# Will this change to a Trainium2 kernel pass its check?

The kernel runs 3 model parts in a row (persimmon, moonl, qwen317) on the 8 cores of one Trainium2 chip. It is written with Tile and Bass and kept as a source tree under src/, which a build step joins into one file. The check builds it, runs it in the instruction-level simulator with the race detector on, and compares the outputs with a reference. The source before the change passes.

## The change

~~~diff
--- a/src/persimmon/attention.py
+++ b/src/persimmon/attention.py
@@ -101,7 +101,7 @@
                 if len(turned_p) > 1:
                     mix_next()
                 if i >= c.TILES - 2:
-                    warm.pe(ctx, 1, plan.w_o[0][:, 0, :], 0)
+                    warm.pe(ctx, 2, plan.w_o[0][:, 0, :], 0)
         while waiting or turned_p:
             if waiting:
                 turn_next()
~~~

## Review

The change raises the second argument of one warm.pe call in src/persimmon/attention.py from 1 to 2, under the condition i >= c.TILES - 2. Where is warm defined, and which other places in src call it?

~~~text
$ grep -rnE warm src
src/schedule.py:2:from src.common import exchange, warm
src/schedule.py:113:        warm.pe(ctx, 6, plan.w_o[:, 0, :512])
src/common/warm.py:5:    ps = Banks(ctx, "warm", [bank]).next([P, 512], F32)
src/persimmon/attention.py:2:from src.common import evac, order, softmax, turn, warm
src/persimmon/attention.py:53:        warm.pe(ctx, 20, plan.xs[0][:, :512])
src/persimmon/attention.py:104:                    warm.pe(ctx, 1, plan.w_o[0][:, 0, :], 0)
src/persimmon/attention.py:112:        warm.pe(ctx, 4, plan.w_o[0][:, 0, :])
~~~

The grep showed line 5 of src/common/warm.py, which takes a tile named warm, and calls at lines 53, 104 and 112 of src/persimmon/attention.py and line 113 of src/schedule.py. What does the second argument count, and which PSUM bank does the fourth name?

~~~text
$ cat -n src/common/warm.py | sed -n '1,40p'
1	from src.common.arena import Banks
2	from src.common.types import F32, P
3	BANK = 7
4	def pe(ctx, count, values, bank=BANK):
5	    ps = Banks(ctx, "warm", [bank]).next([P, 512], F32)
6	    for _ in range(count):
7	        ctx.nc.tensor.matmul(ps[:], ctx.const.ident[:], values, start=True, stop=True)
~~~

Which banks, tiles and engine orders surround the call at line 104?

~~~text
$ cat -n src/persimmon/attention.py | sed -n '1,80p'
1	from concourse import mybir
2	from src.common import evac, order, softmax, turn, warm
3	from src.common.arena import Banks
4	from src.common.types import BF, CORES, F32, P
5	from src.persimmon import config as c
6	from src.persimmon import heads, ln1, loads, qkv
7	BEHIND, AHEAD = 2, 2
8	def scores(ctx, plan, i, h, ring):
9	    nc, n = ctx.nc, 128 * (i + 1)
10	    s = ring.next([P, max(n, 512)], F32)
11	    for a in range(0, n, 512):
12	        b = min(a + 512, n)
13	        nc.tensor.matmul(s[:, a:b], plan.qT[:, h, 128 * i : 128 * i + 128], plan.kT[:, h // 2, a:b], start=True, stop=b < n)
14	    nc.tensor.matmul(s[:, n - 128 : n], ctx.const.ident[:], ctx.const.mask[:], start=False, stop=True)
15	    return s
16	def turn_p(ctx, i, p, ps_t):
17	    ps, pT = ps_t.next([P, c.TILES, P], BF), ctx.tile("pT", [P, c.TILES, P], BF)
18	    turn.blocks(ctx, ps, p, 0, i + 1)
19	    evac.copy(ctx, pT[:, : i + 1, :], ps[:, : i + 1, :], on="act")
20	    return pT
21	def mix(ctx, plan, i, heads, out):
22	    for k in range(i + 1):
23	        for h, pT in heads:
24	            lo = 64 * (h % 2)
25	            ctx.nc.tensor.matmul(out[lo : lo + 64, :], plan.v[:, k, 64 * h : 64 * h + 64], pT[:, k, :], start=k == 0, stop=k == i)
26	def run(ctx, plan, begin_next):
27	    nc = ctx.nc
28	    plan.qT, plan.kT = ctx.tile("qT", [P, c.MY_HEADS, c.TOKENS], BF), ctx.tile("kT", [P, c.PAIRS, c.TOKENS], BF)
29	    nc.vector.memset(plan.qT[:], 0.0)
30	    plan.v = ctx.tile("v", [P, c.TILES, c.MY_COLS], BF)
31	    plan.send = ctx.tile("mix_out", [P, CORES, c.PAIRS, c.TILES, 16], BF)
32	    plan.h = ctx.tile("h", [P, c.KT, c.TOKENS], BF)
33	    ps_qk, ps_v, ps_t, ps_m = (Banks(ctx, name, [bank]) for name, bank in (("qk", 0), ("v", 1), ("turn", 6), ("mix", 7)))
34	    one_bank, two_banks, ps_ln = Banks(ctx, "s", [2, 3, 4]), Banks(ctx, "s2", [2, 4]), Banks(ctx, "ln1", [5])
35	    early, waiting, turned_p, turned, normed = Banks(ctx, "ln1", [2, 3, 4, 5]), [], [], {}, {}
36	    def turn_next():
37	        i, h, p = waiting.pop(0)
38	        turned_p.append((i, h, turn_p(ctx, i, p, ps_t)))
39	    def mix_next():
40	        (i, h, first), (_, _, second) = turned_p.pop(0), turned_p.pop(0)
41	        out = ps_m.next([P, P], F32)
42	        mix(ctx, plan, i, ((h, first), (h + 1, second)), out)
43	        evac.copy(ctx, plan.send[:, :, h // 2, i, :], out[:].rearrange("p (s j) -> p s j", j=16), on="dve")
44	    def after_quarter(project, n):
45	        if n == 1:
46	            turned[project.i] = heads.norm_and_turn(ctx, plan, project.i, project.qk)
47	        if n == 3:
48	            evac.copy(ctx, plan.v[:, project.i, :], project.v[:, 0, :], on="act")
49	    with ctx.tc.manual_schedule(engines={mybir.EngineType.PE}):
50	        normed[0] = ln1.rows(ctx, plan, 0)
51	        for half, on in enumerate(("act", "dve")):
52	            ln1.transpose(ctx, plan, 0, normed[0], half, early, on)
53	        warm.pe(ctx, 20, plan.xs[0][:, :512])
54	        ln1.share_moments(ctx, plan)
55	        ctx.const.rest(ctx, ctx.trigger)
56	        small_pieces = heads.load_tables(ctx, plan, slice(1, c.TILES), plan.moments_arrived)
57	        heads.tables(ctx, plan, slice(0, 1))
58	        order.behind(ctx, ctx.const.widen_first(), plan.own_moments, "DVE takes the moments ahead of the vectors")
59	        ctx.stream.hold(plan.moments_arrived)
60	        loads.x(ctx, plan, (2, 3, 4, 5))
61	        ctx.stream.hold(small_pieces)
62	        loads.o(ctx, plan)
63	        loads.own_rows(ctx, plan, small_pieces)
64	        ctx.const.load_later(ctx)
65	        bias_ring = Banks(ctx, "bias", [6, 7])
66	        for i in range(AHEAD):
67	            project = qkv.Project(ctx, plan, i, ps_qk, ps_v)
68	            for n in range(4):
69	                if i == 0 and n % 2 == 0:
70	                    qkv.bias_rows(ctx, plan, bias_ring, n // 2)
71	                    qkv.scale_weights(ctx, plan, n // 2)
72	                project.quarter(n)
73	                if i:
74	                    after_quarter(project, n)
75	            normed[i + 1] = ln1.rows(ctx, plan, i + 1)
76	            if i == 0:
77	                for n in range(4):
78	                    after_quarter(project, n)
79	                heads.tables(ctx, plan, slice(1, c.TILES))
80	            for half, on in enumerate(("act", "dve")):
~~~

Which instructions stand before and after the warm calls at lines 104 and 112 of src/persimmon/attention.py, in the loop and in the drain that follows?

~~~text
$ cat -n src/persimmon/attention.py | sed -n '80,150p'
80	            for half, on in enumerate(("act", "dve")):
81	                ln1.transpose(ctx, plan, i + 1, normed[i + 1], half, early, on)
82	        normed[AHEAD + 1] = ln1.rows(ctx, plan, AHEAD + 1)
83	        for i in range(c.TILES):
84	            qkv.transpose(ctx, plan, i, turned[i], ps_t)
85	            project = qkv.Project(ctx, plan, i + AHEAD, ps_qk, ps_v) if i + AHEAD < c.TILES else None
86	            for h in range(c.MY_HEADS):
87	                n, ahead = 128 * (i + 1), i + AHEAD + 1
88	                s = scores(ctx, plan, i, h, one_bank if n <= 512 else two_banks)
89	                p, one = ctx.tile("p", [P, c.TOKENS], BF), ctx.tile("one", [P, 4], F32)
90	                softmax.rows(ctx, p[:, :n], s[:, :n], one, nc.vector)
91	                waiting.append((i, h, p))
92	                if len(waiting) > BEHIND:
93	                    turn_next()
94	                if project:
95	                    project.quarter(h)
96	                    after_quarter(project, h)
97	                if h < 2 and ahead < c.TILES:
98	                    ln1.transpose(ctx, plan, ahead, normed[ahead], h, ps_ln, "act")
99	                if h == 2 and ahead + 1 < c.TILES:
100	                    normed[ahead + 1] = ln1.rows(ctx, plan, ahead + 1)
101	                if len(turned_p) > 1:
102	                    mix_next()
103	                if i >= c.TILES - 2:
104	                    warm.pe(ctx, 1, plan.w_o[0][:, 0, :], 0)
105	        while waiting or turned_p:
106	            if waiting:
107	                turn_next()
108	            if len(turned_p) > 1:
109	                mix_next()
110	        for begin in begin_next:
111	            begin()
112	        warm.pe(ctx, 4, plan.w_o[0][:, 0, :])
~~~

Line 7 of warm.py issues count matmuls into one tile of the given bank, and line 104 uses bank 0, which line 33 also gives to ps_qk; line 85 builds no Project once i + AHEAD reaches c.TILES. warm.py imports Banks from src/common/arena.py. How does Banks.next place a tile?

~~~text
$ cat -n src/common/arena.py | sed -n '1,80p'
1	from contextlib import ExitStack
2	from src.common.places import PLACES, SBUF_KB
3	KB = 1024
4	BANK = 2 * KB
5	SIZE = {"bfloat16": 2, "float32": 4}
6	class Arena:
7	    def __init__(self, tc):
8	        self.stack, self.count, self.turns = ExitStack(), 0, {}
9	        self.sb = self.stack.enter_context(tc.sbuf_pool(name="arena", bufs=1))
10	        self.ps = self.stack.enter_context(tc.psum_pool(name="banks", bufs=1))
11	    def _tag(self, name):
12	        self.count += 1
13	        return f"{name}_{self.count}"
14	    def tile(self, name, shape, dtype):
15	        size, *slots = PLACES[name]
16	        turn = self.turns[name] = self.turns.get(name, -1) + 1
17	        offset, need = int(slots[turn % len(slots)] * KB), SIZE[dtype.name]
18	        for n in shape[1:]:
19	            need *= n
20	        assert need <= size * KB and offset + need <= SBUF_KB * KB and offset % 32 == 0, (name, need, size, offset)
21	        return self.sb.tile(shape, dtype, name=name, tag=self._tag(name), offset=offset)
22	    def bank(self, name, shape, dtype, bank):
23	        return self.ps.tile(shape, dtype, name=name, tag=self._tag(name), offset=bank * BANK)
24	    def close(self):
25	        self.stack.close()
26	class Banks:
27	    def __init__(self, ctx, name, banks):
28	        self.mem, self.name, self.banks, self.turn = ctx.mem, name, list(banks), 0
29	    def next(self, shape, dtype):
30	        bank = self.banks[self.turn % len(self.banks)]
31	        self.turn += 1
32	        return self.mem.bank(self.name, shape, dtype, bank)
~~~

The warm call at line 113 of src/schedule.py stands in the file that likely ties the layers together. What follows the attention run there?

~~~text
$ cat -n src/schedule.py | sed -n '1,80p'
1	from concourse import mybir
2	from src.common import exchange, warm
3	from src.common.arena import Banks
4	from src.common.types import ENGINES
5	from src.moonl import attention as m_attention
6	from src.moonl import down as m_down
7	from src.moonl import latent
8	from src.moonl import loads as m_loads
9	from src.moonl import oproj as m_oproj
10	from src.moonl import query
11	from src.moonl import up as m_up
12	from src.moonl.plan import Plan as Moonl
13	from src.persimmon import attention, down, heads, ln1, ln2, loads, oproj, up
14	from src.persimmon import config as p
15	from src.persimmon.plan import Plan as Persimmon
16	from src.qwen317 import attention as q_attention
17	from src.qwen317 import heads as q_heads
18	from src.qwen317 import loads as q_loads
19	from src.qwen317 import out, take
20	from src.qwen317.plan import Plan as Qwen
21	def persimmon(ctx, plan, after):
22	    loads.x(ctx, plan, (0,))
23	    loads.qkv(ctx, plan)
24	    loads.mine(ctx, plan)
25	    loads.x(ctx, plan, (1,))
26	    ctx.const.first(ctx)
27	    heads.load_tables(ctx, plan, slice(0, 1))
28	    loads.biases(ctx, plan)
29	    attention.run(ctx, plan, oproj.begin(ctx, plan))
30	    loads.up(ctx, plan)
31	    loads.down(ctx, plan)
32	    ctx.stage()
33	    ctx.const.later(ctx)
34	    oproj.run(ctx, plan)
35	    ctx.stage()
36	    ln2.run(ctx, plan)
37	    ctx.stream.hold(plan.hg_arrived)
38	    m_loads.q(ctx, after)
39	    up.run(ctx, plan)
40	    m_loads.lift(ctx, after)
41	    ctx.stage()
42	    m_loads.tables(ctx, after)
43	    q_loads.masks(ctx, later := Qwen())
44	    q_loads.tables(ctx, later)
45	    finish = down.run(ctx, plan, lambda a: moonl_begins(ctx, plan, after, a), lambda a: load_ahead(ctx, plan, after, a))
46	    ctx.stage()
47	    return finish, later
48	def load_ahead(ctx, before, plan, a):
49	    if a:
50	        ctx.stream.hold(before.sent[a])
51	        m_loads.o(ctx, plan, a - 1)
52	    if a == 1:
53	        m_loads.turn_lift(ctx, plan)
54	def moonl_begins(ctx, before, plan, a):
55	    plan.y0 = before.y
56	    if a < latent.CHUNKS:
57	        latent.squares(ctx, plan, a)
58	    if a == latent.CHUNKS - 1:
59	        latent.norm(ctx, plan)
60	def moonl(ctx, plan, after, finish_before):
61	    latent.turn_own(ctx, plan)
62	    latent.project(ctx, plan)
63	    with ctx.tc.manual_schedule(engines={mybir.EngineType.PE}):
64	        query.run(ctx, plan, lambda: latent.turn_all(ctx, plan))
65	        finish_before()
66	    ctx.stream.hold(plan.lat_arrived)
67	    keys = [q_loads.keys(ctx, quarter) for quarter in range(4)]
68	    m_loads.mlp(ctx, plan)
69	    q_loads.weights(ctx, after)
70	    m_attention.run(ctx, plan)
71	    m_attention.lift(ctx, plan)
72	    ctx.stage()
73	    m_oproj.run(ctx, plan)
74	    ctx.stage()
75	    ring = Banks(ctx, "kT", [2, 3])
76	    for quarter in (0, 1):
77	        q_loads.turn_keys(ctx, after, quarter, keys[quarter], ring)
78	    ctx.stage()
79	    q_loads.gain(ctx, after)
80	    ctx.stream.hold(plan.hg_arrived)
~~~

arena.py lines 26 to 32 take a new pool tile at a bank offset for each next, and schedule.py line 29 passes oproj.begin into attention.run. Which banks does src/persimmon/oproj.py set up in begin, behind the warm matmuls?

~~~text
$ cat -n src/persimmon/oproj.py | sed -n '1,60p'
1	from src.common import exchange
2	from src.common.arena import Banks
3	from src.common.pipeline import Pipeline
4	from src.common.types import BF, CORES, F32, P
5	from src.persimmon import config as c
6	def begin(ctx, plan):
7	    ring, plan.x1_ps = Banks(ctx, "x1_ps", [0, 1, 2, 3]), []
8	    return [lambda a=a, step=step: _begin(ctx, plan, ring, a, step) for a in range(4) for step in range(2)]
9	def _begin(ctx, plan, ring, a, step):
10	    n, cols = c.MY_TOKENS, slice(512 * a, 512 * a + 512)
11	    if step == 0:
12	        plan.x1_ps.append(ring.next([n, 512], F32))
13	        ctx.nc.tensor.matmul(plan.x1_ps[a][:], ctx.const.ones[32:33, :n], plan.rows[32:33, cols], start=True, stop=False)
14	    else:
15	        ctx.nc.tensor.matmul(plan.x1_ps[a][:], ctx.const.ident[:n, :n], plan.x[:, cols], start=False, stop=False)
16	def run(ctx, plan):
17	    n, got = c.MY_TOKENS, ctx.tile("mix_in", [P, CORES, c.PAIRS * c.MY_TOKENS], BF)
18	    exchange.scatter(ctx, "mix", got[:], plan.send[:].rearrange("p s a i j -> p s (a i j)"))
19	    with Pipeline(ctx, "oproj", ("full",)).section() as s:
20	        for a, y in enumerate(plan.x1_ps):
21	            for k in range(c.KT):
22	                mix = got[:, k // c.PAIRS, (k % c.PAIRS) * n : (k % c.PAIRS) * n + n]
23	                last = ctx.nc.tensor.matmul(y[:], mix, plan.w_o[a][:, k, :], start=False, stop=k == c.KT - 1)
24	            s.add("full", last)
25	            s.finish([y, plan.w_o[a]], "full")
26	        s.finish([got], "full")
~~~

The calls at lines 104 and 112 read plan.w_o[0], and line 62 of attention.py calls loads.o of src/persimmon/loads.py. How is w_o[0] allocated and loaded?

~~~text
$ cat -n src/persimmon/loads.py | sed -n '1,70p'
1	import concourse.bass as bass
2	from src.common import order
3	from src.common.stream import small
4	from src.common.types import BF, OWN, P
5	from src.persimmon import config as c
6	def x(ctx, plan, tiles):
7	    for i in tiles:
8	        plan.xs[i] = ctx.tile("x", [P, c.WIDTH], BF)
9	        ctx.stream.load(plan.xs[i], (plan.xs[i][:], ctx.ins["persimmon_x"][128 * i : 128 * i + 128, :]))
10	def mine(ctx, plan):
11	    pid = ctx.nc.scalar.partition_id()
12	    plan.x_mine = ctx.tile("x_mine", [P, c.WIDTH], BF)
13	    small(ctx, plan.x_mine[:], ctx.ins["persimmon_x"][bass.ds(c.moments_tile(pid) * P, P), :])
14	def own_rows(ctx, plan, behind):
15	    pid = ctx.nc.gpsimd.partition_id()
16	    plan.x = ctx.tile("x_own", [c.MY_TOKENS, c.WIDTH], BF)
17	    for i in range(c.TILES):
18	        dma = small(ctx, plan.x[OWN * i : OWN * i + OWN, :], ctx.ins["persimmon_x"][bass.ds(pid * OWN + 128 * i, OWN), :], "gpsimd")
19	        order.after(ctx, dma, behind, "what comes earlier goes first")
20	def qkv(ctx, plan):
21	    plan.w_in = []
22	    for names in ("qk", "v"):
23	        w = ctx.tile(f"w_{names}_in", [P, len(names), c.KT, c.MY_COLS], BF)
24	        ctx.stream.load(w, *((w[:, n], ctx.ins[f"persimmon_w_{name}"].rearrange("(p k) c -> p k c", p=P)) for n, name in enumerate(names)))
25	        plan.w_in.append(w)
26	def biases(ctx, plan):
27	    plan.rows = ctx.tile("rows", [96, c.WIDTH], BF)
28	    plan.b_qkv = ctx.tile("b_qkv", [1, 3, c.MY_COLS], BF)
29	    for n, name in enumerate("qkv"):
30	        small(ctx, plan.b_qkv[:, n, :], ctx.ins[f"persimmon_b_{name}"].unsqueeze(0), "gpsimd")
31	    small(ctx, plan.rows[32:33, :], ctx.ins["persimmon_b_o"].unsqueeze(0), "gpsimd")
32	    small(ctx, plan.rows[64:65, :], ctx.ins["persimmon_b_down"].unsqueeze(0), "gpsimd")
33	def columns(ctx, weight, name, shape, count, order):
34	    tiles = []
35	    for a in range(count):
36	        tile, width = ctx.tile(name, shape, BF), shape[-1]
37	        ctx.stream.rows(tile, ctx.ins[weight][:, width * a : width * a + width], order=order)
38	        tiles.append(tile)
39	    return tiles
40	def o(ctx, plan):
41	    plan.w_o = columns(ctx, "persimmon_w_o", "w_o", [P, c.KT, 512], 4, "(k p) c -> p k c")
42	def up(ctx, plan):
43	    plan.w_up = columns(ctx, "persimmon_w_up", "w_up", [P, c.KT, 512], 2, "(p k) c -> p k c")
44	def down(ctx, plan):
45	    plan.w_down = columns(ctx, "persimmon_w_down", "w_down", [P, c.HT, 512], 4, "(k p) c -> p k c")
~~~

oproj.py line 7 takes bank 0 to 3 for x1_ps. loads.py line 37 loads each w_o tile with ctx.stream.rows, and line 3 names src/common/stream.py. What does w_o[0] wait for?

~~~text
$ cat -n src/common/stream.py | sed -n '1,40p'
1	from concourse import mybir
2	from src.common.types import P
3	RING = 10
4	_SYNC = mybir.DependencyInfo(mybir.DependencyClass.Sync, mybir.DependencyReason.DATA)
5	class Stream:
6	    def __init__(self, ctx):
7	        self.ctx, self.behind, self.count = ctx, None, 0
8	        self.ring = [ctx.tc.alloc_semaphore(f"stream_{n}") for n in range(RING)]
9	    def hold(self, wait):
10	        self.behind = wait
11	    def load(self, tile, *pieces):
12	        tc, sem = self.ctx.tc, self.ring[self.count % RING]
13	        self.count += 1
14	        with tc.tile_critical(name=f"load_{self.count}", done={(sem, 16 * len(pieces)): [tile]}) as section:
15	            for out, in_ in pieces:
16	                self.ctx.nc.sync.dma_start(out=out, in_=in_).then_inc(sem, 16)
17	        if self.behind is not None:
18	            tc.add_manual_dep(section, self.behind.ins.name, _SYNC, reason="the exchange has the DMA engines")
19	    def rows(self, tile, weight, step=None, order="(p k) c -> p k c", view=None):
20	        source, view = weight.rearrange(order, p=P), tile if view is None else view
21	        count = source.shape[1]
22	        step = step or count
23	        self.load(tile, *((view[:, k : k + step, :], source[:, k : k + step, :]) for k in range(0, count, step)))
24	def small(ctx, out, in_, queue="scalar"):
25	    return getattr(ctx.nc, queue).dma_start(out=out, in_=in_)
~~~

Line 103 of attention.py compares i with c.TILES - 2. What are TILES, MY_HEADS and the related sizes in src/persimmon/config.py?

~~~text
$ grep -rnE = src/persimmon/config.py
2:TOKENS, WIDTH, HEADS, HEAD, HIDDEN = 768, 2048, 32, 64, 8192
3:ROT = 16
4:EPS = 1e-5
5:SCALE = 0.125
6:TILES = TOKENS // 128
7:KT = WIDTH // 128
8:MY_HEADS = HEADS // CORES
9:PAIRS = MY_HEADS // 2
10:MY_COLS = MY_HEADS * HEAD
11:MY_TOKENS = TILES * OWN
12:MY_HIDDEN = HIDDEN // CORES
13:HT = MY_HIDDEN // 128
14:EIGHT = ("core_a", "core_b", "hbm")
15:SHARDS = {
~~~

The extra matmul writes bank 0 again without a read between. What do the docs say of release of a tile?

~~~text
$ grep -rnE 'same engine|in program order|manual_schedule|overlap.*(pool|tile)|PSUM.*(race|overwrit)' docs
(library or docs, not printed)
~~~

The grep pointed to docs/trainium-docs/programming-models/02-tile.md line 48 on overlapping offset tiles. Which earlier accesses does a tile's first write wait for?

~~~text
$ cat -n docs/trainium-docs/programming-models/02-tile.md | sed -n '40,62p'
(library or docs, not printed)
~~~

The open hazards are bank 0 sharing, w_o[0] arrival and overwrite, semaphore counts and PE order.

## Verdict

1. The change adds one matmul to each warm.pe call at attention.py line 104. TILES is 768 // 128 = 6, so the calls run for i = 4 and 5.
2. Bank 0: attention.py line 85 builds the last Project at i = 3. The warm tile is one tile per call (warm.py line 5), and by 02-tile.md line 48 its first write waits for the last use of any tile that was written to the same place before it. The extra write follows on the PE. x1_ps[0] (oproj.py lines 7 to 13) opens after line 105's drain with start=True, so no accumulation is lost.
3. w_o[0]: the added read follows a read of the same operand, behind the same done value of stream.py line 14. oproj.py line 23 reads the tile later, so its bytes stay live longer anyway.
4. Counts: warm.py marks no semaphore.
5. Blocking: PE order is manual; the added matmul needs nothing its predecessor lacked.
6. The weightiest risk is a shifted schedule on other engines. A shift likely costs time only; this one is not closed by a read of the scheduler. The change should pass.

Forecast: passes.

## The check

~~~text
tile_stack_persimmon_moonl_qwen317.py: 45 modules, 1609 lines
Relative error of output 0 in the simulator: 3.826e-03
Relative error of output 1 in the simulator: 5.262e-03
Relative error of output 2 in the simulator: 5.652e-03
1 passed
~~~

## What the pass rests on

The check passed with relative errors 3.826e-03, 5.262e-03 and 5.652e-03 for outputs 0 to 2. Safety in bank 0 rests on line 103, which starts the warm calls after the last Project. Does the kernel fail when the warm calls begin one tile earlier, at i = 3?

Line 103 of attention.py keeps the warm tiles off bank 0 until the last Project has ended, since line 85 builds none for i = 4 or 5. With i = 3 admitted, a warm tile follows quarter(0) while the qk tile in bank 0 still needs quarter(1) and the reads of heads.py. Its first matmul has to wait for that last use, yet the manual PE order puts quarter(1) behind it. The kernel should fail as a cycle at the build.

~~~diff
--- a/src/persimmon/attention.py
+++ b/src/persimmon/attention.py
@@ -100,7 +100,7 @@
                     normed[ahead + 1] = ln1.rows(ctx, plan, ahead + 1)
                 if len(turned_p) > 1:
                     mix_next()
-                if i >= c.TILES - 2:
+                if i >= c.TILES - 3:
                     warm.pe(ctx, 2, plan.w_o[0][:, 0, :], 0)
         while waiting or turned_p:
             if waiting:
~~~

The build should stop with a deadlock from Tile's scheduler on the PE: the warm tile at i = 3, h = 0 likely waits for the release of the qk tile in bank 0. The 8 cores should never run.

~~~text
tile_stack_persimmon_moonl_qwen317.py: 45 modules, 1609 lines
E   concourse.bass_interp.DeadlockException: Deadlock detected!
E   Tile w_down_1458 (needed by I-5003, InstRemoteWaitInc from src/common/stream.py:14) is waiting for a slot of tag 'w_down_266' of pool 'arena' (bufs=1); live tiles on the bytes of that tag's free slots: w_qkv_366.
E   Tile w_down_1463 (needed by I-5008, InstRemoteWaitInc from src/common/stream.py:14) is waiting for a slot of tag 'w_down_267' of pool 'arena' (bufs=1); live tiles on the bytes of that tag's free slots: w_qkv_366.
E   Tile w_down_1468 (needed by I-5013, InstRemoteWaitInc from src/common/stream.py:14) is waiting for a slot of tag 'w_down_268' of pool 'arena' (bufs=1); live tiles on the bytes of that tag's free slots: w_qkv_366.
E   Tile w_down_1473 (needed by I-5018, InstRemoteWaitInc from src/common/stream.py:14) is waiting for a slot of tag 'w_down_269' of pool 'arena' (bufs=1); live tiles on the bytes of that tag's free slots: bias_346.
E   Tile warm_1047 (needed by I-1048, InstMatmult from src/common/warm.py:7) is waiting for a slot of tag 'warm_174' of pool 'banks' (bufs=1); live tiles on the bytes of that tag's free slots: qk_1022.
E   If tiles on the same bytes must be live at the same time, give one of them other bytes, for example with offset= or a larger ring window.
Core 0 deadlocked waiting for tile slot w_down_1458 (space=SB, bytes=1048576, tag=Some("w_down_266_arena_95")) in I-5003
Core 0 deadlocked waiting for tile slot w_down_1463 (space=SB, bytes=1048576, tag=Some("w_down_267_arena_95")) in I-5008
Core 0 deadlocked waiting for tile slot w_down_1468 (space=SB, bytes=1048576, tag=Some("w_down_268_arena_95")) in I-5013
Core 0 deadlocked waiting for tile slot w_down_1473 (space=SB, bytes=1048576, tag=Some("w_down_269_arena_95")) in I-5018
Core 0 deadlocked waiting for tile slot warm_1047 (space=PSUM, bytes=262144, tag=Some("warm_174_banks_98")) in I-1048
(cores stuck: [0]; every core's waits and its program are in check.log)
1 failed
~~~

## Why

The change adds a second matmul to each warm.pe call at line 104 of src/persimmon/attention.py. It writes the same bank 0 tile (warm.py line 5) and reads the same slice of plan.w_o[0] as the first. Line 103 admits these calls for i = 4 and 5, where line 85 builds no Project; this kernel passed. With i = 3 admitted, Tile's scheduler reported a deadlock: warm_1047 waited for bytes of the live tile qk_1022. After the call at h = 0, the written order still has the next quarter (line 95) and the use of project.qk (line 46), with the PE under manual_schedule (line 49); no run lifts that order. In these runs, bank 0 warm calls after the last Project's quarters held with one or two matmuls each; calls starting among those quarters, with two each, deadlocked.

Read before the verdict: src/common/warm.py:1-40, src/persimmon/attention.py:1-80, src/persimmon/attention.py:80-150, src/common/arena.py:1-80, src/schedule.py:1-80, src/persimmon/oproj.py:1-60, src/persimmon/loads.py:1-70, src/common/stream.py:1-40, docs/trainium-docs/programming-models/02-tile.md:40-62.
